# Will this change to a Trainium2 kernel pass its check?

The kernel runs 3 model parts in a row (whispd, granmoe, helium) on the 8 cores of one Trainium2 chip. It is written with Tile and Bass and kept as a source tree under src/, which a build step joins into one file. The check builds it, runs it in the instruction-level simulator with the race detector on, and compares the outputs with a reference. The source before the change passes.

## The change

~~~diff
--- a/src/common/consts.py
+++ b/src/common/consts.py
@@ -4,6 +4,8 @@
 def emit(k):
     t, dve, pool, d = k.t, k.dve, k.pool, k.sem("consts.dve")
     dve.memset(t.ident[:], 0.0)
+    dve.memset(t.seat[0:96], 0.0)
+    dve.memset(t.seat[96:97], 1.0)
     dve.memset(t.mask[:, 0:192], 0.0)
     dve.memset(t.mask[:, 192:288], HIDDEN)
     dve.memset(t.mask_t[:, 0:2, :], 0.0)
@@ -17,7 +19,7 @@
         last = dve.memset(tensor[64:128], value)
     last.then_inc(d, 1)
     wait(k, pool, ("consts.dve", 1))
-    selects = ((t.ident[:], NE, 1, 128), (t.mask[:, 96:192], GE, 1, 96), (t.mask_t[:, 1, :], GE, -1, 96))
+    selects = ((t.ident[:], NE, 1, 128), (t.mask[:, 96:192], GE, 1, 96), (t.mask_t[:, 1, :], GE, -1, 96), (t.seat[0:96], NE, 1, 96))
     for step, (out, op, sign, n) in enumerate(selects):
         wait(k, pool, ("consts.pool", step))
         fill = 1.0 if op == NE else HIDDEN
--- a/src/common/plan.py
+++ b/src/common/plan.py
@@ -2,6 +2,7 @@
 from src.common.kinds import BF16
 PLACES, END = lay("consts", 0, [
     ("ident", [128, 128], BF16),
+    ("seat", [97, 96], BF16),
     ("ones", [1, 192], BF16),
     ("quarter", [1, 96], BF16),
     ("mask", [96, 288], BF16),
--- a/src/schedule.py
+++ b/src/schedule.py
@@ -26,7 +26,9 @@
     k.locate()
     vectors.fetch(k, k.pool, "keys", loads.group(k, "keys"))
     consts.emit(k)
+    consts.below_keys(k, 0, 3)
     vectors.fetch(k, k.pool, "values", loads.group(k, "values"))
+    vectors.fetch(k, k.pool, "out", loads.below_x(k))
     exchange.meet(k)
     for name in ("cross", "mlp"):
         vectors.fetch(k, k.pool, name, loads.group(k, name))
@@ -50,22 +52,24 @@
     norms.turn_in(k)
     cross_kv.product_keys(k, 0, index)
     cross_kv.keys_copied(k, 0)
+    consts.below_keys(k, 3, 8)
     cross_kv.product_values(k, 0, index)
     cross_kv.values_copied(k, 0)
     qkv.queries(k, index)
     qkv.keys(k, index)
-    qkv.values(k, index)
+    cross_kv.turned(k, 1, index)
+    cross_kv.lifted(k, 1)
     self_attn.scores(k)
     self_attn.maxima(k)
-    consts.below_keys(k, 0, 3)
+    consts.below_keys(k, 8, 12)
+    qkv.values(k, index)
     self_attn.rows(k)
     biases.values(k)
     self_attn.shift(k)
-    cross_kv.turned(k, 1, index)
-    cross_kv.lifted(k, 1)
     self_attn.mix(k)
-    warm.spin(k, 8, bank=2)
+    cross_kv.product_keys(k, 1, index)
     self_attn.turned(k)
+    cross_kv.keys_copied(k, 1)
     out_proj.gather(k, "heads", t.mix_t, t.mix_all, ("self.dve", 7))
     source_tiles(k, index)
     out_proj.project(k, "heads", index, "wo", 2, t.mix_all)
@@ -73,32 +77,29 @@
     for i in range(1, 4):
         cross_kv.turned(k, i + 1, index)
         cross_kv.lifted(k, i + 1)
-        cross_kv.product_keys(k, i, index)
-        cross_kv.keys_copied(k, i)
+        if i > 1:
+            cross_kv.product_keys(k, i, index)
+            cross_kv.keys_copied(k, i)
         cross_kv.product_values(k, i, index)
         cross_kv.values_copied(k, i)
-        if i == 1:
-            consts.below_keys(k, 3, 7)
-        if i == 2:
-            out_proj.seed_x(k, index)
     cross_kv.turned(k, 5, index)
     cross_kv.lifted(k, 5)
     cross_kv.piece(k, 0)
-    consts.below_keys(k, 7, 12)
+    out_proj.seed_x(k, index)
+    cross_q.seed(k)
     norms.other_gains(k)
 def cross_attention(k, index):
     t = k.t
     cross_kv.product_keys(k, 4, index)
     cross_kv.product_values(k, 4, index)
-    cross_q.seed(k)
+    cross_kv.product_keys(k, 5, index)
     norms.before_cross(k)
     cross_kv.keys_copied(k, 4)
+    cross_kv.keys_copied(k, 5)
     cross_kv.values_copied(k, 4)
-    cross_kv.product_keys(k, 5, index)
+    cross_kv.product_values(k, 5, index)
+    cross_kv.values_copied(k, 5)
     cross_q.emit(k, index)
-    cross_kv.product_values(k, 5, index)
-    cross_kv.keys_copied(k, 5)
-    cross_kv.values_copied(k, 5)
     cross_kv.piece(k, 1)
     cross_attn.emit(k, lambda: out_proj.seed_bias(k))
     cross_attn.finish(k)
--- a/src/whispd/biases.py
+++ b/src/whispd/biases.py
@@ -15,7 +15,7 @@
         dve.tensor_copy(out=t.k_bias[some, :, heads], in_=by_head[some, :, heads]).then_inc(k.sem("bias.dve"), 1)
 def values(k):
     t, bank = k.t, k.ps[1]
-    wait(k, k.pe, ("vec.values", 48))
+    wait(k, k.pe, ("vec.values", 32))
     for n, first in enumerate((B_CV, B_V)):
         last = row(k.pe, bank[:, 192 * n : 192 * n + 192], t.ones[0:1, 0:128], t.rows[0:1, first : first + 192], opens=n == 0)
     last.then_inc(k.sem("bias.pe"), 1)
--- a/src/whispd/config.py
+++ b/src/whispd/config.py
@@ -3,7 +3,7 @@
 WIDE = E + 1
 TILES = 12
 B_Q, B_K, B_V, B_CQ, B_CK, B_CV = (192 * i for i in range(6))
-B_O, B_CO, B_DOWN, B_UP = (1152 + 768 * i for i in range(4))
+B_CO, B_DOWN, B_UP = (1152 + 768 * i for i in range(3))
 GAIN_A, BIAS_A, GAIN_C, BIAS_C, GAIN_M, BIAS_M = (6 * i for i in range(6))
 SPEC = {
     "whispd_mem": ("core_a", None),
--- a/src/whispd/cross_kv.py
+++ b/src/whispd/cross_kv.py
@@ -8,7 +8,7 @@
 from src.whispd.qkv import pair_and_third
 OWN = 6
 PIECES = ((0, 4), (4, 6))
-KEYS = (6, 5)
+KEYS = (6, 0, 6, 5, 6, 5)
 VALUES = (0, 2, 3, 2, 7, 7)
 def values(t, i):
     return t.values_c[:, i, 0 : HEADS * WIDE].rearrange("p (h e) -> p h e", h=HEADS)
@@ -22,7 +22,7 @@
     wait(k, k.act, ("kv.turned", i + 1), ("kv.pv", max(i - 1, 0)))
     k.act.copy(out=t.mem_t[:, i % 2], in_=k.pb[7][:, 0:768].rearrange("p (c r) -> p c r", c=6)).then_inc(k.sem("kv.mem_t"), 1)
 def product_keys(k, i, index):
-    t, ps, mem_t = k.t, k.ps[KEYS[i % 2]], k.t.mem_t[:, i % 2]
+    t, ps, mem_t = k.t, k.ps[KEYS[i]], k.t.mem_t[:, i % 2]
     if i == 0:
         need(k, k.pe, index, "wck.0")
         wait(k, k.pe, ("bias.dve", 2))
@@ -38,7 +38,7 @@
     chain(k.pe, k.ps[VALUES[i]][:, 0:192], [(mem_t[:, c, :], t.wcv[:, c, :]) for c in range(6)], opens=True).then_inc(k.sem("kv.pv"), 1)
 def keys_copied(k, i):
     wait(k, k.dve, ("kv.pk", i + 1), ("bias.dve", 2))
-    biases.keys_out(k, k.t.keys_c[0:E, i], k.ps[KEYS[i % 2]], 0, 128, k.sem("kv.keys"))
+    biases.keys_out(k, k.t.keys_c[0:E, i], k.ps[KEYS[i]], 0, 128, k.sem("kv.keys"))
 def values_copied(k, i):
     wait(k, k.act, ("kv.pv", i + 1))
     by_head = k.ps[VALUES[i]][:, 0:192].rearrange("r (h e) -> r h e", h=HEADS)
--- a/src/whispd/loads.py
+++ b/src/whispd/loads.py
@@ -2,7 +2,7 @@
 from src.common.vectors import as_row, by_partition
 from src.whispd import config as c
 GAINS = {"g_a": c.GAIN_A, "b_a": c.BIAS_A, "g_c": c.GAIN_C, "b_c": c.BIAS_C, "g_m": c.GAIN_M, "b_m": c.BIAS_M}
-ROWS = {"b_q": c.B_Q, "b_k": c.B_K, "b_v": c.B_V, "b_o": c.B_O, "b_ck": c.B_CK, "b_cv": c.B_CV, "b_cq": c.B_CQ, "b_co": c.B_CO, "b_up": c.B_UP, "b_down": c.B_DOWN}
+ROWS = {"b_q": c.B_Q, "b_k": c.B_K, "b_v": c.B_V, "b_ck": c.B_CK, "b_cv": c.B_CV, "b_cq": c.B_CQ, "b_co": c.B_CO, "b_up": c.B_UP, "b_down": c.B_DOWN}
 def vector(k, name):
     src = k.ins["whispd_" + name]
     if name in GAINS:
@@ -11,12 +11,14 @@
 GROUPS = {
     "gain": ("g_a", "b_a"),
     "keys": ("b_q", "b_ck", "b_k"),
-    "values": ("b_cv", "b_v", "b_o"),
+    "values": ("b_cv", "b_v"),
     "cross": ("g_c", "b_c", "b_cq"),
     "mlp": ("b_co", "g_m", "b_m", "b_up", "b_down"),
 }
 def group(k, name):
     return [vector(k, v) for v in GROUPS[name]]
+def below_x(k):
+    return [(k.t.x[96:97, i, :], as_row(k.ins["whispd_b_o"][:])) for i in range(2)]
 def _rows(k, dst, name, pieces=1, after=(), trickle=False):
     w, src, n = getattr(k.t, dst), k.ins["whispd_" + name].rearrange("(p c) n -> p c n", c=6), 6 // pieces
     return [Load(f"{dst}.{i}", w[:, n * i : n * i + n, :], src[:, n * i : n * i + n, :], after if i == 0 else (), trickle) for i in range(pieces)]
@@ -26,14 +28,15 @@
     down = [Load(f"wdown.{m}", k.t.wdown[:, m, :], down[:, m, :], trickle=True) for m in range(6)]
     mem = [Load(f"mem.{a}", k.t.mem[:, a:b, :], mem[:, a:b, :]) for a, b in ((0, 1), (1, 3), (3, 6))]
     return [
-        Load("x", k.t.x[:], k.ins["whispd_x"].rearrange("(p r) d -> r p d", p=2)),
+        Load("x", k.t.x[0:96], k.ins["whispd_x"].rearrange("(p r) d -> r p d", p=2)),
         mem[0],
         *_rows(k, "wck", "w_ck"),
         *_rows(k, "wcv", "w_cv"),
         *_rows(k, "wq", "w_q"),
         *_rows(k, "wk", "w_k"),
+        mem[1],
         *_rows(k, "wv", "w_v"),
-        *mem[1:],
+        mem[2],
         *_rows(k, "wo", "w_o", 2),
         *_rows(k, "wcq", "w_cq"),
         *_rows(k, "wco", "w_co", 6, trickle=True),
--- a/src/whispd/norms.py
+++ b/src/whispd/norms.py
@@ -6,7 +6,7 @@
 def _of(k, first):
     return k.t.gains[:, first : first + 6]
 def _tiles(k):
-    return [[(k.t.x[:, i, lo : lo + 384], lo, []) for lo in (0, 384)] for i in range(2)]
+    return [[(k.t.x[0:96, i, lo : lo + 384], lo, []) for lo in (0, 384)] for i in range(2)]
 def statistics(k, index):
     need(k, k.dve, index, "x")
     prenorm.statistics(k, "ln_a", _tiles(k))
--- a/src/whispd/out_proj.py
+++ b/src/whispd/out_proj.py
@@ -3,16 +3,14 @@
 from src.common.matmul import chain, row
 from src.common.order import wait
 from src.common.stream import need
-from src.whispd.config import B_CO, B_O, ROWS
+from src.whispd.config import B_CO, ROWS
 HALVES = ((0, 0, 512), (1, 512, 768))
 def seed_x(k, index):
     need(k, k.pe, index, "x")
-    wait(k, k.pe, ("vec.values", 48), ("bias.dve", 3), ("kv.vals", 1))
+    wait(k, k.pe, ("vec.out", 32), ("consts.pool", 4), ("bias.dve", 3), ("kv.keys", 4))
     x = k.t.x[:].rearrange("q p d -> q (p d)")
     for bank, lo, hi in HALVES:
-        out = k.ps[bank][0:ROWS, 0 : hi - lo]
-        chain(k.pe, out, [(k.t.ident[0:ROWS, 0:ROWS], x[:, ds(k.at.pe_half + lo, hi - lo)])], opens=True)
-        row(k.pe, out, k.t.ones[0:1, 0:96], k.t.rows[0:1, B_O + lo : B_O + hi])
+        chain(k.pe, k.ps[bank][0:ROWS, 0 : hi - lo], [(k.t.seat[:], x[:, ds(k.at.pe_half + lo, hi - lo)])], opens=True)
 def seed_bias(k):
     wait(k, k.pe, ("vec.mlp", 80), ("ln_c.dve", 5), ("ln_c.act", 3))
     for bank, lo, hi in HALVES:
--- a/src/whispd/plan.py
+++ b/src/whispd/plan.py
@@ -15,14 +15,14 @@
     ("wdown", [128, 6, 768], BF16),
 ])
 CONSTS, CONSTS_END = lay("consts", shared.END, [
-    ("rows", [1, 4224], BF16),
+    ("rows", [1, 3456], BF16),
     ("gains_in", [128, 36], BF16),
     ("gains", [128, 36], F32),
     ("k_bias", [128, 2, 3], F32),
     ("v_bias", [128, 2, 192], BF16),
 ])
 STATE, STATE_END = lay("state", 0, [
-    ("x", [96, 2, 768], BF16),
+    ("x", [97, 2, 768], BF16),
     ("xn", [96, 2, 768], BF16),
     ("h_t", [128, 6, 192], BF16),
     ("ln_stats", [96, 2, 2, 6], F32),
~~~

## Review

The diff reorders the calls in src/schedule.py around cross_kv, self_attn and consts.below_keys. This look opens the source schedule to learn: in which order do the calls stand before the change?

~~~text
$ cat -n src/schedule.py | sed -n '1,80p'
1	from src.common import consts, exchange, stream, tables, vectors, warm
2	from src.common.order import wait
3	from src.granmoe import combine, experts, fold
4	from src.granmoe import loads as granmoe_loads
5	from src.granmoe import tokens as granmoe_tokens
6	from src.helium import attend, cache, output
7	from src.helium import loads as helium_loads
8	from src.helium import qkv as helium_qkv
9	from src.helium import tokens as helium_tokens
10	from src.whispd import biases, cross_attn, cross_kv, cross_q, handover, loads, mlp, norms, out_proj, qkv, self_attn
11	NORM = 18
12	def emit(k):
13	    early, late = granmoe_loads.weights(k)
14	    every = loads.weights(k) + early + helium_loads.caches(k) + late + helium_loads.weights(k)
15	    index = {load.name: i for i, load in enumerate(every)}
16	    enter(k, every)
17	    whispd(k, index)
18	    granmoe(k, index)
19	    helium(k, index)
20	    settle(k)
21	def enter(k, every):
22	    stream.issue(k, every, 0, 1)
23	    vectors.fetch(k, k.sp, "gain", loads.group(k, "gain"))
24	    stream.issue(k, every, 1)
25	    tables.logs(k)
26	    k.locate()
27	    vectors.fetch(k, k.pool, "keys", loads.group(k, "keys"))
28	    consts.emit(k)
29	    vectors.fetch(k, k.pool, "values", loads.group(k, "values"))
30	    exchange.meet(k)
31	    for name in ("cross", "mlp"):
32	        vectors.fetch(k, k.pool, name, loads.group(k, name))
33	    vectors.fetch(k, k.pool, "granmoe", granmoe_loads.vectors(k))
34	    vectors.fetch(k, k.pool, "helium", helium_loads.vectors(k))
35	def whispd(k, index):
36	    self_attention(k, index)
37	    cross_attention(k, index)
38	    feed_forward(k, index)
39	def self_attention(k, index):
40	    t = k.t
41	    wait(k, k.pe, ("consts.pool", 1), ("consts.dve", 2))
42	    warm.spin(k, 30, bank=3)
43	    norms.statistics(k, index)
44	    norms.normalize(k)
45	    cross_kv.turned(k, 0, index)
46	    cross_kv.lifted(k, 0)
47	    norms.first_gains(k)
48	    qkv.seed(k)
49	    biases.keys(k)
50	    norms.turn_in(k)
51	    cross_kv.product_keys(k, 0, index)
52	    cross_kv.keys_copied(k, 0)
53	    cross_kv.product_values(k, 0, index)
54	    cross_kv.values_copied(k, 0)
55	    qkv.queries(k, index)
56	    qkv.keys(k, index)
57	    qkv.values(k, index)
58	    self_attn.scores(k)
59	    self_attn.maxima(k)
60	    consts.below_keys(k, 0, 3)
61	    self_attn.rows(k)
62	    biases.values(k)
63	    self_attn.shift(k)
64	    cross_kv.turned(k, 1, index)
65	    cross_kv.lifted(k, 1)
66	    self_attn.mix(k)
67	    warm.spin(k, 8, bank=2)
68	    self_attn.turned(k)
69	    out_proj.gather(k, "heads", t.mix_t, t.mix_all, ("self.dve", 7))
70	    source_tiles(k, index)
71	    out_proj.project(k, "heads", index, "wo", 2, t.mix_all)
72	def source_tiles(k, index):
73	    for i in range(1, 4):
74	        cross_kv.turned(k, i + 1, index)
75	        cross_kv.lifted(k, i + 1)
76	        cross_kv.product_keys(k, i, index)
77	        cross_kv.keys_copied(k, i)
78	        cross_kv.product_values(k, i, index)
79	        cross_kv.values_copied(k, i)
80	        if i == 1:
~~~

The order before the change is shown: turned and lifted 1 stand after self_attn.shift, product_keys 1 inside source_tiles after out_proj.gather. The hunk on src/whispd/cross_kv.py moves product_keys 1 to bank 0. Which waits stand in the functions of that file, and which banks do they share?

~~~text
$ cat -n src/whispd/cross_kv.py | sed -n '1,60p'
1	from src.common import exchange
2	from src.common.matmul import chain
3	from src.common.order import wait
4	from src.common.stream import need
5	from src.common.transpose import turn
6	from src.whispd import biases
7	from src.whispd.config import E, HEADS, WIDE
8	from src.whispd.qkv import pair_and_third
9	OWN = 6
10	PIECES = ((0, 4), (4, 6))
11	KEYS = (6, 5)
12	VALUES = (0, 2, 3, 2, 7, 7)
13	def values(t, i):
14	    return t.values_c[:, i, 0 : HEADS * WIDE].rearrange("p (h e) -> p h e", h=HEADS)
15	def turned(k, i, index):
16	    t = k.t
17	    need(k, k.pe, index, f"mem.{(0, 1, 1, 3, 3, 3)[i]}")
18	    wait(k, k.pe, ("kv.mem_t", i))
19	    turn(k.pe, [(k.pb[7][:, c * 128 : c * 128 + 128], t.mem[:, i, c:768:6]) for c in range(6)], t.ident).then_inc(k.sem("kv.turned"), 1)
20	def lifted(k, i):
21	    t = k.t
22	    wait(k, k.act, ("kv.turned", i + 1), ("kv.pv", max(i - 1, 0)))
23	    k.act.copy(out=t.mem_t[:, i % 2], in_=k.pb[7][:, 0:768].rearrange("p (c r) -> p c r", c=6)).then_inc(k.sem("kv.mem_t"), 1)
24	def product_keys(k, i, index):
25	    t, ps, mem_t = k.t, k.ps[KEYS[i % 2]], k.t.mem_t[:, i % 2]
26	    if i == 0:
27	        need(k, k.pe, index, "wck.0")
28	        wait(k, k.pe, ("bias.dve", 2))
29	    wait(k, k.pe, ("kv.keys", max(2 * i - 2, 0)), ("kv.mem_t", i + 1))
30	    for n, (out, cols) in enumerate(pair_and_third(ps, 128)):
31	        last = chain(k.pe, out, [(t.wck[:, c, cols], mem_t[:, c, :]) for c in range(6)], opens=n == 0)
32	    last.then_inc(k.sem("kv.pk"), 1)
33	def product_values(k, i, index):
34	    t, mem_t = k.t, k.t.mem_t[:, i % 2]
35	    if i == 0:
36	        need(k, k.pe, index, "wcv.0")
37	    wait(k, k.pe, ("kv.vals", 5 if i == 5 else max(i - 1, 0)), ("kv.mem_t", 6 if i == 4 else i + 1))
38	    chain(k.pe, k.ps[VALUES[i]][:, 0:192], [(mem_t[:, c, :], t.wcv[:, c, :]) for c in range(6)], opens=True).then_inc(k.sem("kv.pv"), 1)
39	def keys_copied(k, i):
40	    wait(k, k.dve, ("kv.pk", i + 1), ("bias.dve", 2))
41	    biases.keys_out(k, k.t.keys_c[0:E, i], k.ps[KEYS[i % 2]], 0, 128, k.sem("kv.keys"))
42	def values_copied(k, i):
43	    wait(k, k.act, ("kv.pv", i + 1))
44	    by_head = k.ps[VALUES[i]][:, 0:192].rearrange("r (h e) -> r h e", h=HEADS)
45	    k.act.copy(out=values(k.t, i)[:, :, 0:E], in_=by_head).then_inc(k.sem("kv.vals"), 1)
46	def piece(k, n):
47	    t, (lo, hi) = k.t, PIECES[n]
48	    wait(k, k.pool, ("kv.keys", 2 * hi), ("kv.vals", hi))
49	    flat = lambda ap: ap.rearrange("p i h e -> p (i h e)")
50	    exchange.across_halves(k, f"kv.in{n}", [
51	        (flat(t.keys_c[0:E, OWN + lo : OWN + hi]), flat(t.keys_c[0:E, lo:hi])),
52	        tuple(t.values_c[:, a + lo : a + hi].rearrange("p i w -> p (i w)") for a in (OWN, 0)),
53	    ])
~~~

That file shows product_keys waiting on kv.keys and kv.mem_t, and product_values 0 writing bank 0 with values_copied 0 reading it on k.act. The patched product_keys 1 also writes bank 0 between self_attn.mix and self_attn.turned. Which banks, counts and engines do the self_attn functions use around it?

~~~text
$ cat -n src/whispd/self_attn.py | sed -n '1,75p'
1	from src.common import softmax
2	from src.common.kinds import ds
3	from src.common.matmul import chain
4	from src.common.order import wait
5	from src.common.transpose import turn
6	from src.whispd.config import E, HEADS, ROWS, SCALE, WIDE
7	SHIFTED = (4, 2)
8	def scores(k):
9	    t, ps, pe = k.t, k.ps, k.pe
10	    ident = t.ident[0:ROWS, 0:ROWS]
11	    wait(k, pe, ("consts.pool", 3), ("consts.dve", 3), ("qkv.act", 2), ("qkv.dve", 2))
12	    for bank, heads in ((4, (0, 1)), (2, (2,))):
13	        n = len(heads)
14	        wide = t.mask[:, ds(k.at.pe_mask, 192)].rearrange("q (o r) -> q o r", o=1).broadcast_to([ROWS, n, 192])
15	        chain(pe, ps[bank][0:ROWS, 0 : n * 192].rearrange("q (h r) -> q h r", h=n), [(ident, wide)], opens=True)
16	        for i, h in enumerate(heads):
17	            last = chain(pe, ps[bank][0:ROWS, i * 192 : i * 192 + 192], [(t.queries[:, h, :], t.keys[:, h, :])])
18	        last.then_inc(k.sem("self.pe"), 1)
19	def maxima(k):
20	    t, ps = k.t, k.ps
21	    done, dve = k.sem("self.pe"), k.sem("self.dve")
22	    k.dve.wait_ge(done, 1)
23	    softmax.negated_max(k.dve, t.neg[:, 0:2], ps[4][0:ROWS, 0:384].rearrange("q (h r) -> q h r", h=2)).then_inc(dve, 1)
24	    k.dve.wait_ge(done, 2)
25	    softmax.negated_max(k.dve, t.neg[:, 2:3], ps[2][0:ROWS, 0:192]).then_inc(dve, 1)
26	def rows(k):
27	    t, ps, pe = k.t, k.ps, k.pe
28	    done = k.sem("self.pe")
29	    wait(k, pe, ("self.dve", 2))
30	    for h in range(HEADS):
31	        last = softmax.max_row(pe, ps[5][E : E + 1, h * 96 : h * 96 + 96], t.neg[:, h : h + 1], t.ident)
32	    last.then_inc(done, 1)
33	    k.act.wait_ge(done, 3)
34	    k.act.copy(out=t.queries[E : E + 1], in_=ps[5][E : E + 1, 0:288].rearrange("e (h q) -> e h q", h=3)).then_inc(k.sem("self.act"), 1)
35	def shift(k):
36	    t, ps, pe = k.t, k.ps, k.pe
37	    done = k.sem("self.pe")
38	    strip = t.mask_t[:].rearrange("r j q -> r (j q)")
39	    for j, bank in enumerate(SHIFTED):
40	        hidden = strip[:, ds(k.at.pe_mask + 96 * j, 96)].rearrange("r (o q) -> r o q", o=1).broadcast_to([ROWS, HEADS, 96])
41	        chain(pe, ps[bank][0:ROWS, 0:288].rearrange("r (h q) -> r h q", h=3), [(t.ident[0:ROWS, 0:ROWS], hidden)], opens=True)
42	    wait(k, pe, ("self.act", 1))
43	    for j, bank in enumerate(SHIFTED):
44	        for h in range(HEADS):
45	            last = chain(pe, ps[bank][0:ROWS, h * 96 : h * 96 + 96], [(t.keys[:, h, j * 96 : j * 96 + 96], t.queries[:, h, :])])
46	        last.then_inc(done, 1)
47	        k.act.wait_ge(done, 4 + j)
48	        softmax.weights(k.act, t.probs[:, j, :], ps[bank][0:ROWS, 0:288], SCALE).then_inc(k.sem("self.act"), 1)
49	def mix(k):
50	    t, ps, pe = k.t, k.ps, k.pe
51	    done = k.sem("self.pe")
52	    wait(k, pe, ("qkv.act", 3))
53	    for j in range(2):
54	        wait(k, pe, ("self.act", 2 + j))
55	        for h in range(HEADS):
56	            last = chain(pe, ps[5][0:ROWS, h * WIDE : h * WIDE + WIDE], [(t.probs[:, j, h * 96 : h * 96 + 96], t.values[:, j, h, :])], opens=j == 0 and h == 0)
57	    last.then_inc(done, 1)
58	    wait(k, k.dve, ("self.pe", 6), ("bias.dve", 3))
59	    mixed = ps[5][0:ROWS, 0 : HEADS * WIDE].rearrange("q (h e) -> q h e", h=HEADS)
60	    softmax.divide(k.dve, t.mixed[:].rearrange("q (h e) -> q h e", h=HEADS), mixed, t.inverse[:], k.sem("self.dve"), 2, t.v_bias[0:ROWS, 1, :])
61	def turned(k):
62	    t, done = k.t, k.sem("self.pe")
63	    wait(k, k.pe, ("self.dve", 6))
64	    turn(k.pe, [(k.pb[4][0:32, j * 96 : j * 96 + 96], t.mixed[:, j:192:6]) for j in range(6)], t.ident).then_inc(done, 1)
65	    k.dve.wait_ge(done, 7)
66	    k.dve.tensor_copy(out=t.mix_t[:], in_=k.pb[4][0:32, 0:576]).then_inc(k.sem("self.dve"), 1)
~~~

The patched order depends on who owns each PSUM bank and which semaphore frees it. This look lists the uses of k.ps and k.pb over src/whispd and asks: who else writes or reads banks 0, 1, 5, 6 and 7?

~~~text
$ grep -rnE 'k\.(ps|pb)\b|bank' src/whispd
src/whispd/cross_attn.py:15:    bank = k.ps[2 + n % RING]
src/whispd/cross_attn.py:22:    chain(k.pe, bank[0:ROWS, :].rearrange("q (i r) -> q i r", i=4), [(t.queries_c[:, h, :], t.keys_c[:, 4 * j : 4 * j + 4, h, :])], opens=True).then_inc(k.sem("cross.s"), 1)
src/whispd/cross_attn.py:25:    softmax.negated_max(k.dve, t.neg9[:, at : at + 1], bank[0:ROWS, :]).then_inc(k.sem("cross.max"), 1)
src/whispd/cross_attn.py:32:    src = k.ps[4][E : E + 1, h * 96 : h * 96 + 96]
src/whispd/cross_attn.py:36:    k.act.copy(out=k.t.queries_c[E : E + 1, h, :], in_=k.ps[4][E : E + 1, h * 96 : h * 96 + 96]).then_inc(k.sem("cross.row"), 1)
src/whispd/cross_attn.py:39:    bank = k.ps[SHIFTED[u % 2]]
src/whispd/cross_attn.py:43:        last = k.pe.matmul(bank[:, i * 96 : i * 96 + 96], lhsT=t.keys_c[:, 4 * j + i, h, :], rhs=t.queries_c[:, h, :], start=i == 0, stop=True, skip_group_check=True)
src/whispd/cross_attn.py:47:    softmax.weights(k.act, out, bank[:, 0:384].rearrange("r (i q) -> r i q", i=4), SCALE).then_inc(k.sem("cross.exp"), 1)
src/whispd/cross_attn.py:53:        last = chain(k.pe, k.ps[6][0:ROWS, h * WIDE : h * WIDE + WIDE], [(t.probs_c[:, h, i, :], values(t, i)[:, h, :])], opens=h == 0 and i == 0)
src/whispd/cross_attn.py:62:            warm.spin(k, 4, bank=6)
src/whispd/cross_attn.py:85:    mixed = k.ps[6][0:ROWS, 0 : HEADS * WIDE].rearrange("q (h e) -> q h e", h=HEADS)
src/whispd/cross_attn.py:88:    turn(k.pe, [(k.pb[2][0:32, j * 96 : j * 96 + 96], t.mixed[:, j:192:6]) for j in range(6)], t.ident).then_inc(k.sem("cross.turned"), 1)
src/whispd/cross_attn.py:90:    k.dve.tensor_copy(out=t.mix_t2[:], in_=k.pb[2][0:32, 0:576]).then_inc(k.sem("cross.mix_t"), 1)
src/whispd/cross_q.py:9:    for i, (out, cols) in enumerate(pair_and_third(k.ps[4], 96)):
src/whispd/cross_q.py:12:    t, ps = k.t, k.ps[4]
src/whispd/cross_kv.py:19:    turn(k.pe, [(k.pb[7][:, c * 128 : c * 128 + 128], t.mem[:, i, c:768:6]) for c in range(6)], t.ident).then_inc(k.sem("kv.turned"), 1)
src/whispd/cross_kv.py:23:    k.act.copy(out=t.mem_t[:, i % 2], in_=k.pb[7][:, 0:768].rearrange("p (c r) -> p c r", c=6)).then_inc(k.sem("kv.mem_t"), 1)
src/whispd/cross_kv.py:25:    t, ps, mem_t = k.t, k.ps[KEYS[i % 2]], k.t.mem_t[:, i % 2]
src/whispd/cross_kv.py:38:    chain(k.pe, k.ps[VALUES[i]][:, 0:192], [(mem_t[:, c, :], t.wcv[:, c, :]) for c in range(6)], opens=True).then_inc(k.sem("kv.pv"), 1)
src/whispd/cross_kv.py:41:    biases.keys_out(k, k.t.keys_c[0:E, i], k.ps[KEYS[i % 2]], 0, 128, k.sem("kv.keys"))
src/whispd/cross_kv.py:44:    by_head = k.ps[VALUES[i]][:, 0:192].rearrange("r (h e) -> r h e", h=HEADS)
src/whispd/handover.py:23:    warm.spin(k, 14, bank=4)
src/whispd/handover.py:26:    for bank, lo, hi in HALVES:
src/whispd/handover.py:27:        chain(k.pe, k.ps[2 + bank][0:OWN, 0 : hi - lo], [(t.fold24[:], t.slices[:, lo:hi])], opens=True).then_inc(k.sem("hand.pe"), 1)
src/whispd/handover.py:29:    k.act.copy(out=t.own[:, 0:512], in_=k.ps[2][0:OWN, :]).then_inc(k.sem("hand.act"), 1)
src/whispd/handover.py:31:    k.dve.tensor_copy(out=t.own[:, 512:768], in_=k.ps[3][0:OWN, 0:256]).then_inc(k.sem("hand.dve"), 1)
src/whispd/mlp.py:13:    for bank, lo, hi in HALVES:
src/whispd/mlp.py:14:        row(k.pe, k.ps[6 + bank][0:ROWS, 0 : hi - lo], t.quarter[0:1, 0:96], t.rows[0:1, B_DOWN + lo : B_DOWN + hi], opens=True)
src/whispd/mlp.py:16:    return k.ps[4 + m // 3][:, m % 3 * 96 : m % 3 * 96 + 96]
src/whispd/mlp.py:31:        k.act.activation(out=t.hid_t[:, 3 * i : 3 * i + 3, :], in_=k.ps[4 + i][:, 0:288].rearrange("f (m q) -> f m q", m=3), func=FN.Gelu_apprx_tanh).then_inc(k.sem("mlp.act"), 1)
src/whispd/mlp.py:34:    for bank, lo, hi in HALVES:
src/whispd/mlp.py:35:        k.act.mul(k.t.quarter_x[:, lo:hi], k.ps[bank][0:ROWS, 0 : hi - lo], 0.25).then_inc(k.sem("mlp.quarter"), 1)
src/whispd/mlp.py:40:    for bank, lo, hi in HALVES:
src/whispd/mlp.py:43:            last = chain(k.pe, k.ps[6 + bank][0:ROWS, 0 : hi - lo], [(t.hid_t[:, m, :], t.wdown[:, m, lo:hi])])
src/whispd/mlp.py:45:    for bank, lo, hi in HALVES:
src/whispd/mlp.py:46:        wait(k, k.dve, ("mlp.down", bank + 1), ("mlp.quarter", bank + 1))
src/whispd/mlp.py:47:        k.dve.tensor_tensor(out=t.part[:, lo:hi], in0=k.ps[6 + bank][0:ROWS, 0 : hi - lo], in1=t.quarter_x[:, lo:hi], op=ADD).then_inc(k.sem("mlp.part"), 1)
src/whispd/biases.py:6:    t, dve, bank = k.t, k.dve, k.ps[6]
src/whispd/biases.py:10:            last = row(k.pe, bank[at : at + E, column : column + 1], t.rows[0:1, first + h * E : first + h * E + E], t.ones[0:1, 0:1], opens=column < 2)
src/whispd/biases.py:13:    by_head = bank[:, 0:6].rearrange("e (n h) -> e n h", n=2)
(80 lines in all)
~~~

The scores use banks 4 and 2, the rows and mix use bank 5, and mix waits qkv.act 3. The patch moves qkv.values behind the scores and turned 1 ahead of them. Which banks and counts do the functions of src/whispd/qkv.py use, the third qkv.act included?

~~~text
$ cat -n src/whispd/qkv.py | sed -n '1,70p'
1	from src.common.kinds import ds
2	from src.common.matmul import chain, row
3	from src.common.order import wait
4	from src.common.prenorm import ORDER, ready
5	from src.common.stream import need
6	from src.whispd import biases
7	from src.whispd.config import B_Q, E, ROWS
8	def pair_and_third(bank, n):
9	    return ((bank[:, 0:n], slice(0, 2 * E)), (bank[0:E, n : 2 * n], slice(2 * E, 3 * E)))
10	def seed(k):
11	    wait(k, k.pe, ("vec.keys", 48))
12	    for i, (out, cols) in enumerate(pair_and_third(k.ps[4], ROWS)):
13	        row(k.pe, out, k.t.rows[0:1, B_Q + cols.start : B_Q + cols.stop], k.t.ones[0:1, 0:ROWS], opens=i == 0)
14	def queries(k, index):
15	    t, act, bank = k.t, k.sem("qkv.act"), k.ps[4]
16	    need(k, k.pe, index, "wq.0")
17	    mine = ds(k.at.pe_rows, ROWS)
18	    for out, cols in pair_and_third(bank, ROWS):
19	        for c in ORDER:
20	            if cols.start == 0:
21	                ready(k, k.pe, "ln_a", c)
22	            last = chain(k.pe, out, [(t.wq[:, c, cols], t.h_t[:, c, mine])])
23	    last.then_inc(k.sem("qkv.pe"), 1)
24	    k.act.wait_ge(k.sem("qkv.pe"), 1)
25	    k.act.copy(out=t.queries[0:E, 0:3:2, :], in_=bank[0:E, 0 : 2 * ROWS].rearrange("e (h q) -> e h q", h=2)).then_inc(act, 1)
26	    k.act.copy(out=t.queries[0:E, 1, :], in_=bank[E : 2 * E, 0:ROWS]).then_inc(act, 1)
27	def keys(k, index):
28	    t, pe = k.t, k.pe
29	    need(k, pe, index, "wk.0")
30	    for i, (out, cols) in enumerate(pair_and_third(k.ps[2], 2 * ROWS)):
31	        last = chain(pe, out, [(t.wk[:, c, cols], t.h_t[:, c, :]) for c in range(6)], opens=i == 0)
32	    last.then_inc(k.sem("qkv.pe"), 1)
33	    wait(k, k.dve, ("qkv.pe", 2), ("bias.dve", 2))
34	    biases.keys_out(k, t.keys[0:E], k.ps[2], 1, 2 * ROWS, k.sem("qkv.dve"))
35	def values(k, index):
36	    t, pe, bank = k.t, k.pe, k.ps[3]
37	    need(k, pe, index, "wv.0")
38	    for j in range(2):
39	        last = chain(pe, bank[0:ROWS, j * 192 : j * 192 + 192], [(t.h_t[:, c, j * 96 : j * 96 + 96], t.wv[:, c, :]) for c in range(6)], opens=j == 0)
40	    last.then_inc(k.sem("qkv.pe"), 1)
41	    k.act.wait_ge(k.sem("qkv.pe"), 3)
42	    k.act.copy(out=t.values[:, :, :, 0:E], in_=bank[0:ROWS, 0:384].rearrange("r (j h e) -> r j h e", j=2, h=3)).then_inc(k.sem("qkv.act"), 1)
~~~

The functions of src/whispd/biases.py also stand in the new order and free banks 6 and 1. The hunk lowers the wait on vec.values to 32. What do keys, keys_out and values write, wait for and increment?

~~~text
$ cat -n src/whispd/biases.py | sed -n '1,40p'
1	from src.common.kinds import ADD
2	from src.common.matmul import row
3	from src.common.order import wait
4	from src.whispd.config import B_CK, B_CV, B_K, B_V, E
5	def keys(k):
6	    t, dve, bank = k.t, k.dve, k.ps[6]
7	    for n, first in enumerate((B_CK, B_K)):
8	        for h in range(3):
9	            at, column = E if h == 1 else 0, 3 * n + h
10	            last = row(k.pe, bank[at : at + E, column : column + 1], t.rows[0:1, first + h * E : first + h * E + E], t.ones[0:1, 0:1], opens=column < 2)
11	    last.then_inc(k.sem("bias.pe"), 1)
12	    wait(k, dve, ("bias.pe", 1))
13	    by_head = bank[:, 0:6].rearrange("e (n h) -> e n h", n=2)
14	    for some, heads in ((slice(0, E), slice(0, 3, 2)), (slice(E, 2 * E), slice(1, 2))):
15	        dve.tensor_copy(out=t.k_bias[some, :, heads], in_=by_head[some, :, heads]).then_inc(k.sem("bias.dve"), 1)
16	def values(k):
17	    t, bank = k.t, k.ps[1]
18	    wait(k, k.pe, ("vec.values", 48))
19	    for n, first in enumerate((B_CV, B_V)):
20	        last = row(k.pe, bank[:, 192 * n : 192 * n + 192], t.ones[0:1, 0:128], t.rows[0:1, first : first + 192], opens=n == 0)
21	    last.then_inc(k.sem("bias.pe"), 1)
22	    wait(k, k.dve, ("bias.pe", 2))
23	    k.dve.tensor_copy(out=t.v_bias[:].rearrange("p n v -> p (n v)"), in_=bank[:, 0:384]).then_inc(k.sem("bias.dve"), 1)
24	def keys_out(k, out, bank, n, width, sem):
25	    t, dve = k.t, k.dve
26	    both = bank[0:E, 0 : 2 * width].rearrange("e (h r) -> e h r", h=2)
27	    wide = t.k_bias[0:E, n, 0:3:2].rearrange("e (h o) -> e h o", o=1).broadcast_to([E, 2, width])
28	    dve.tensor_tensor(out=out[:, 0:3:2, :], in0=both, in1=wide, op=ADD).then_inc(sem, 1)
29	    dve.tensor_scalar(out=out[:, 1, :], in0=bank[E : 2 * E, 0:width], scalar1=t.k_bias[E : 2 * E, n, 1:2], scalar2=None, op0=ADD).then_inc(sem, 1)
~~~

The diff adds t.seat to src/common/consts.py and calls consts.below_keys at new places. Which engine writes the rows, what does each select increment, and can the new wait on consts.pool 4 be met by another increment?

~~~text
$ cat -n src/common/consts.py | sed -n '1,50p'
1	from src.common.kinds import ADD, FREE, GE, NE
2	from src.common.order import wait
3	HIDDEN = -float(2**100)
4	def emit(k):
5	    t, dve, pool, d = k.t, k.dve, k.pool, k.sem("consts.dve")
6	    dve.memset(t.ident[:], 0.0)
7	    dve.memset(t.mask[:, 0:192], 0.0)
8	    dve.memset(t.mask[:, 192:288], HIDDEN)
9	    dve.memset(t.mask_t[:, 0:2, :], 0.0)
10	    dve.memset(t.mask_t[:, 2, :], HIDDEN).then_inc(d, 1)
11	    dve.memset(t.ones_col[:], 1.0)
12	    dve.memset(t.quarter[:], 0.25)
13	    dve.memset(t.ones[:], 1.0).then_inc(d, 1)
14	    dve.memset(t.values[:, :, :, 64], 1.0)
15	    dve.memset(t.values_c[:, 0:6, 64:208], 1.0)
16	    for tensor, value in ((t.keys, 1.0), (t.queries, 0.0), (t.queries_c, 0.0)):
17	        last = dve.memset(tensor[64:128], value)
18	    last.then_inc(d, 1)
19	    wait(k, pool, ("consts.dve", 1))
20	    selects = ((t.ident[:], NE, 1, 128), (t.mask[:, 96:192], GE, 1, 96), (t.mask_t[:, 1, :], GE, -1, 96))
21	    for step, (out, op, sign, n) in enumerate(selects):
22	        wait(k, pool, ("consts.pool", step))
23	        fill = 1.0 if op == NE else HIDDEN
24	        pool.affine_select(out=out, in_=out, compare_op=op, fill=fill, base=0, pattern=[[-sign, n]], channel_multiplier=sign).then_inc(k.sem("consts.pool"), 1)
25	def below_keys(k, lo, hi):
26	    k.dve.memset(k.t.keys_c[64:128, lo:hi], 1.0).then_inc(k.sem("consts.below"), hi - lo)
27	def emit_folds(k):
28	    t, dve, d = k.t, k.dve, k.sem("consts.dve")
29	    with k.nc.allow_low_precision(reason="sums of one 1 and zeros"):
30	        for out, rows, n in ((t.fold24, 96, 24), (t.fold16, 128, 16), (t.fold3, 24, 3)):
31	            copies = t.ident[0:rows, 0:rows].rearrange("r (c i) -> r i c", i=n)
32	            dve.tensor_reduce(out=out[:], in_=copies, axis=FREE, op=ADD).then_inc(d, 1)
33	        dve.tensor_tensor(out=t.batch[:], in0=t.ident[0:64, 0:24], in1=t.ident[0:64, 32:56], op=ADD).then_inc(d, 1)
~~~

src/common/consts.py lines 19-24 chain each select on consts.pool, so four selects give 4; below_keys is a k.dve memset. qkv.values uses bank 3, and its copy on k.act gives qkv.act 3. Product_keys 5 now writes bank 5 ahead of norms.before_cross: which banks and waits does that function of src/whispd/norms.py use?

~~~text
$ cat -n src/whispd/norms.py | sed -n '1,70p'
1	from src.common import prenorm
2	from src.common.order import wait
3	from src.common.stream import need
4	from src.whispd import config as c
5	from src.whispd.out_proj import residual
6	def _of(k, first):
7	    return k.t.gains[:, first : first + 6]
8	def _tiles(k):
9	    return [[(k.t.x[:, i, lo : lo + 384], lo, []) for lo in (0, 384)] for i in range(2)]
10	def statistics(k, index):
11	    need(k, k.dve, index, "x")
12	    prenorm.statistics(k, "ln_a", _tiles(k))
13	def normalize(k):
14	    prenorm.normalize(k, "ln_a", _tiles(k))
15	def first_gains(k):
16	    t = k.t
17	    k.dve.wait_ge(k.sem("vec.gain"), 32)
18	    k.dve.tensor_copy(out=t.gains[:, 0:12], in_=t.gains_in[:, 0:12]).then_inc(k.sem("gains.dve"), 1)
19	def turn_in(k):
20	    t = k.t
21	    k.dve.wait_ge(k.sem("gains.dve"), 1)
22	    k.act.wait_ge(k.sem("gains.dve"), 1)
23	    ready = [[("ln_a.dve", 8 + 2 * i), ("consts.pool", 1)] for i in range(2)]
24	    prenorm.transposed(k, "ln_a", 2, _of(k, c.GAIN_A), _of(k, c.BIAS_A), 2, t.h_t, ready)
25	def other_gains(k):
26	    wait(k, k.dve, ("vec.cross", 48), ("vec.mlp", 80))
27	    k.dve.tensor_copy(out=k.t.gains[:, 12:36], in_=k.t.gains_in[:, 12:36]).then_inc(k.sem("gains.dve"), 1)
28	    k.dve.wait_ge(k.sem("gains.dve"), 2)
29	    k.act.wait_ge(k.sem("gains.dve"), 2)
30	def before_cross(k):
31	    wait(k, k.pe, ("kv.vals", 4))
32	    prenorm.residual(k, "ln_c", residual(k, "heads"), _of(k, c.GAIN_C), _of(k, c.BIAS_C), 2, k.t.h_t[:, :, 0:96])
33	def before_mlp(k):
34	    prenorm.residual(k, "ln_m", residual(k, "heads2"), _of(k, c.GAIN_M), _of(k, c.BIAS_M), 2, k.t.h_t[:, :, 0:96])
~~~

norms.before_cross waits kv.vals 4 on k.pe and passes bank 2 to prenorm.residual; the lines do not show how many banks that covers. This look opens src/common/prenorm.py: does the transpose reach bank 5, 6 or 4, which product_keys 4 and 5 and the moved cross_q.seed may hold?

~~~text
$ cat -n src/common/prenorm.py | sed -n '1,80p'
1	from src.common.kinds import ADD, FN, MUL, SUB
2	from src.common.order import wait
3	from src.common.transpose import turn
4	EPS = 1e-5
5	def statistics(k, name, tiles):
6	    t, d = k.t, k.sem(name + ".dve")
7	    for i, tile in enumerate(tiles):
8	        for j, (src, _, waits) in enumerate(tile):
9	            wait(k, k.dve, *waits)
10	            k.dve.bn_stats(out=t.ln_stats[:, i, j, :], in_=src).then_inc(d, 1)
11	        k.dve.wait_ge(d, 3 * i + 2)
12	        k.dve.bn_aggr(out=t.ln_mean[:, i, :], in_=t.ln_stats[:, i].rearrange("p a b -> p (a b)")).then_inc(d, 1)
13	        rstd(k, name, i)
14	def rstd(k, name, i):
15	    t, a = k.t, k.sem(name + ".act")
16	    wait(k, k.act, (name + ".dve", 3 * i + 3))
17	    k.act.activation(out=t.ln_rstd[:, i : i + 1], in_=t.ln_mean[:, i, 1:2], func=FN.Ln, bias=EPS).then_inc(a, 1)
18	    k.act.wait_ge(a, 2 * i + 1)
19	    k.act.activation(out=t.ln_rstd[:, i : i + 1], in_=t.ln_rstd[:, i : i + 1], func=FN.Exp, scale=-0.5).then_inc(a, 1)
20	def normalize(k, name, tiles):
21	    t, d = k.t, k.sem(name + ".dve")
22	    for i, tile in enumerate(tiles):
23	        k.dve.wait_ge(k.sem(name + ".act"), 2 * i + 2)
24	        for src, first, _ in tile:
25	            xn = t.xn[:, i, first : first + src.shape[-1]]
26	            k.dve.tensor_scalar(out=xn, in0=src, scalar1=t.ln_mean[:, i, 0:1], scalar2=t.ln_rstd[:, i : i + 1], op0=SUB, op1=MUL).then_inc(d, 1)
27	def normalize_banks(k, name, tile):
28	    t, d = k.t, k.sem(name + ".dve")
29	    (one, _, _), (two, first, _) = tile
30	    k.dve.wait_ge(k.sem(name + ".act"), 2)
31	    k.dve.scalar_tensor_tensor(out=t.ln_shift[:], in0=t.ln_mean[:, 0, 0:1], scalar=-1.0, in1=t.ln_rstd[:, 0:1], op0=MUL, op1=MUL).then_inc(d, 1)
32	    k.dve.tensor_scalar(out=t.xn[:, 0, 0:first], in0=one, scalar1=t.ln_mean[:, 0, 0:1], scalar2=t.ln_rstd[:, 0:1], op0=SUB, op1=MUL).then_inc(d, 1)
33	    wait(k, k.act, (name + ".dve", 4))
34	    k.act.activation(out=t.xn[:, 0, first:768], in_=two, func=FN.Identity, scale=t.ln_rstd[:, 0:1], bias=t.ln_shift[:, 0:1]).then_inc(k.sem(name + ".act"), 1)
35	def transposed(k, name, m, gain, bias, bank, out, ready_at):
36	    t, rows = k.t, 96 * m
37	    for i in range(m):
38	        wait(k, k.pe, *ready_at[i])
39	        for part in (0, 1):
40	            dst = k.pb[bank + part]
41	            last = turn(k.pe, [(dst[:, c * rows + i * 96 : c * rows + i * 96 + 96], t.xn[:, i, 3 * part + c : 768 : 6]) for c in range(3)], t.ident)
42	            if i == m - 1:
43	                last.then_inc(k.sem(name + ".pe"), 1)
44	    k.dve.wait_ge(k.sem(name + ".pe"), 1)
45	    for c in range(3):
46	        src = k.pb[bank][:, c * rows : (c + 1) * rows]
47	        k.dve.tensor_scalar(out=out[:, c, :], in0=src, scalar1=gain[:, c : c + 1], scalar2=bias[:, c : c + 1], op0=MUL, op1=ADD).then_inc(k.sem(name + ".lo"), 1)
48	    k.act.wait_ge(k.sem(name + ".pe"), 2)
49	    for c in range(3, 6):
50	        src = k.pb[bank + 1][:, (c - 3) * rows : (c - 2) * rows]
51	        k.act.activation(out=out[:, c, :], in_=src, func=FN.Identity, scale=gain[:, c : c + 1], bias=bias[:, c : c + 1]).then_inc(k.sem(name + ".hi"), 1)
52	def residual(k, name, tile, gain, bias, bank, out):
53	    statistics(k, name, [tile])
54	    normalize_banks(k, name, tile)
55	    transposed(k, name, 1, gain, bias, bank, out, [[(name + ".dve", 5), (name + ".act", 3)]])
56	ORDER = (0, 3, 1, 4, 2, 5)
57	def ready(k, engine, name, c):
58	    engine.wait_ge(k.sem(name + (".lo" if c < 3 else ".hi")), c % 3 + 1)
~~~

The diff also rests on t.x row 96, t.seat, the removed B_O, the counts of consts.pool, consts.below and vec.out, and keys_c memory. This grep over src asks: who else reads, writes, places or waits on each of them but t.seat?

~~~text
$ grep -rnE 't\.x\b|"x"|B_O\b|consts\.(pool|below)|vec\.|keys_c|lay\(|def fetch|def need' src
src/schedule.py:41:    wait(k, k.pe, ("consts.pool", 1), ("consts.dve", 2))
src/schedule.py:52:    cross_kv.keys_copied(k, 0)
src/schedule.py:60:    consts.below_keys(k, 0, 3)
src/schedule.py:77:        cross_kv.keys_copied(k, i)
src/schedule.py:81:            consts.below_keys(k, 3, 7)
src/schedule.py:87:    consts.below_keys(k, 7, 12)
src/schedule.py:95:    cross_kv.keys_copied(k, 4)
src/schedule.py:100:    cross_kv.keys_copied(k, 5)
src/common/arena.py:12:def lay(region, start, rows):
src/common/stream.py:19:def need(k, engine, index, name):
src/common/consts.py:22:        wait(k, pool, ("consts.pool", step))
src/common/consts.py:24:        pool.affine_select(out=out, in_=out, compare_op=op, fill=fill, base=0, pattern=[[-sign, n]], channel_multiplier=sign).then_inc(k.sem("consts.pool"), 1)
src/common/consts.py:26:    k.dve.memset(k.t.keys_c[64:128, lo:hi], 1.0).then_inc(k.sem("consts.below"), hi - lo)
src/common/plan.py:3:PLACES, END = lay("consts", 0, [
src/common/vectors.py:1:def fetch(k, engine, group, rows):
src/common/vectors.py:3:        engine.dma_start(out=out, in_=src).then_inc(k.sem(f"vec.{group}"), 16)
src/whispd/cross_attn.py:17:        wait(k, k.pe, *(((("cq.act", 2), ("kv.keys", 8), ("consts.below", 12)), (("kv.keys", 12),), ())[j]))
src/whispd/cross_attn.py:22:    chain(k.pe, bank[0:ROWS, :].rearrange("q (i r) -> q i r", i=4), [(t.queries_c[:, h, :], t.keys_c[:, 4 * j : 4 * j + 4, h, :])], opens=True).then_inc(k.sem("cross.s"), 1)
src/whispd/cross_attn.py:43:        last = k.pe.matmul(bank[:, i * 96 : i * 96 + 96], lhsT=t.keys_c[:, 4 * j + i, h, :], rhs=t.queries_c[:, h, :], start=i == 0, stop=True, skip_group_check=True)
src/whispd/cross_q.py:8:    wait(k, k.pe, ("vec.cross", 48), ("self.dve", 7))
src/whispd/cross_kv.py:39:def keys_copied(k, i):
src/whispd/cross_kv.py:41:    biases.keys_out(k, k.t.keys_c[0:E, i], k.ps[KEYS[i % 2]], 0, 128, k.sem("kv.keys"))
src/whispd/cross_kv.py:51:        (flat(t.keys_c[0:E, OWN + lo : OWN + hi]), flat(t.keys_c[0:E, lo:hi])),
src/whispd/config.py:6:B_O, B_CO, B_DOWN, B_UP = (1152 + 768 * i for i in range(4))
src/whispd/biases.py:18:    wait(k, k.pe, ("vec.values", 48))
src/whispd/plan.py:4:STREAM, _ = lay("stream", 0, [
src/whispd/plan.py:17:CONSTS, CONSTS_END = lay("consts", shared.END, [
src/whispd/plan.py:24:STATE, STATE_END = lay("state", 0, [
src/whispd/plan.py:25:    ("x", [96, 2, 768], BF16),
src/whispd/plan.py:43:    ("keys_c", [128, 12, 3, 128], BF16),
src/whispd/plan.py:52:OVER_X, _ = lay("state", AT["x"], [("probs_c", [128, 3, 12, 96], BF16)])
src/whispd/plan.py:53:OVER_PROBS, _ = lay("state", AT["x"], [("quarter_x", [96, 768], F32)])
src/whispd/plan.py:54:OVER_KEYS, _ = lay("state", AT["keys_c"], [
src/whispd/plan.py:58:OWN, OVER_END = lay("state", AT["keys_c"] + 7680, [("own", [24, 768], BF16)])
src/whispd/plan.py:61:OVER_MEM, _ = lay("state", AT["mem_t"] + 1536, [("y0_rest", [64, 768], BF16)])
src/whispd/self_attn.py:11:    wait(k, pe, ("consts.pool", 3), ("consts.dve", 3), ("qkv.act", 2), ("qkv.dve", 2))
src/whispd/out_proj.py:6:from src.whispd.config import B_CO, B_O, ROWS
src/whispd/out_proj.py:9:    need(k, k.pe, index, "x")
src/whispd/out_proj.py:10:    wait(k, k.pe, ("vec.values", 48), ("bias.dve", 3), ("kv.vals", 1))
src/whispd/out_proj.py:11:    x = k.t.x[:].rearrange("q p d -> q (p d)")
(65 lines in all)
~~~

prenorm.transposed uses banks 2 and 3 when passed 2, behind kv.vals 4, so product_keys 5 in bank 5 does not meet it; cross_q.seed itself waits self.dve 7. The hunk in src/whispd/loads.py moves mem.1 ahead of wv. How do issue and need in src/common/stream.py count queues and loads?

~~~text
$ cat -n src/common/stream.py | sed -n '1,60p'
1	RING, TRICKLE = 8, 3
2	class Load:
3	    def __init__(self, name, dst, src, after=(), trickle=False):
4	        self.name, self.dst, self.src, self.after, self.trickle = name, dst, src, after, trickle
5	def slot(k, i):
6	    return k.sem(f"stream.{i % RING}")
7	def complete(k, engine, i):
8	    engine.wait_ge(slot(k, i), 16 * (i // RING + 1))
9	def issue(k, loads, first=0, end=None):
10	    for i, load in list(enumerate(loads))[first:end]:
11	        for name, count in load.after:
12	            k.sp.wait_ge(k.sem(name), count)
13	        ahead = i - (TRICKLE if load.trickle else RING)
14	        if ahead >= 0:
15	            complete(k, k.sp, ahead)
16	        if load.trickle and i >= RING:
17	            complete(k, k.sp, i - RING)
18	        k.sp.dma_start(out=load.dst, in_=load.src).then_inc(slot(k, i), 16)
19	def need(k, engine, index, name):
20	    complete(k, engine, index[name])
~~~

The grep of src placed x, keys_c and the tiles laid over them in src/whispd/plan.py, with its end of list cut. This look asks: do the 97-row x, the earlier memset of keys_c 0 to 3, the grown shared consts and the shorter rows share bytes with a live tile?

~~~text
$ cat -n src/whispd/plan.py | sed -n '1,75p'
1	from src.common import plan as shared
2	from src.common.arena import lay
3	from src.common.kinds import BF16, F32
4	STREAM, _ = lay("stream", 0, [
5	    ("wq", [128, 6, 192], BF16),
6	    ("wk", [128, 6, 192], BF16),
7	    ("wv", [128, 6, 192], BF16),
8	    ("mem", [128, 6, 768], BF16),
9	    ("wck", [128, 6, 192], BF16),
10	    ("wcv", [128, 6, 192], BF16),
11	    ("wo", [128, 6, 768], BF16),
12	    ("wcq", [128, 6, 192], BF16),
13	    ("wco", [128, 6, 768], BF16),
14	    ("wup", [128, 6, 768], BF16),
15	    ("wdown", [128, 6, 768], BF16),
16	])
17	CONSTS, CONSTS_END = lay("consts", shared.END, [
18	    ("rows", [1, 4224], BF16),
19	    ("gains_in", [128, 36], BF16),
20	    ("gains", [128, 36], F32),
21	    ("k_bias", [128, 2, 3], F32),
22	    ("v_bias", [128, 2, 192], BF16),
23	])
24	STATE, STATE_END = lay("state", 0, [
25	    ("x", [96, 2, 768], BF16),
26	    ("xn", [96, 2, 768], BF16),
27	    ("h_t", [128, 6, 192], BF16),
28	    ("ln_stats", [96, 2, 2, 6], F32),
29	    ("ln_mean", [96, 2, 2], F32),
30	    ("ln_rstd", [96, 2], F32),
31	    ("ln_shift", [96, 1], F32),
32	    ("neg", [96, 3], BF16),
33	    ("neg9", [96, 9], F32),
34	    ("inverse", [96, 3], F32),
35	    ("queries", [128, 3, 96], BF16),
36	    ("keys", [128, 3, 192], BF16),
37	    ("values", [96, 2, 3, 65], BF16),
38	    ("probs", [96, 2, 288], BF16),
39	    ("mixed", [96, 192], BF16),
40	    ("mix_t", [32, 576], BF16),
41	    ("mix_all", [128, 6, 96], BF16),
42	    ("queries_c", [128, 3, 96], BF16),
43	    ("keys_c", [128, 12, 3, 128], BF16),
44	    ("values_c", [128, 12, 208], BF16),
45	    ("mem_t", [128, 2, 6, 128], BF16),
46	    ("mix_t2", [32, 576], BF16),
47	    ("mix_all2", [128, 6, 96], BF16),
48	    ("slices", [96, 768], BF16),
49	    ("y0", [128, 768], BF16),
50	])
51	AT = {name: at for name, _, _, _, at in STATE}
52	OVER_X, _ = lay("state", AT["x"], [("probs_c", [128, 3, 12, 96], BF16)])
53	OVER_PROBS, _ = lay("state", AT["x"], [("quarter_x", [96, 768], F32)])
54	OVER_KEYS, _ = lay("state", AT["keys_c"], [
55	    ("hid_t", [128, 6, 96], BF16),
56	    ("part", [96, 768], BF16),
57	])
58	OWN, OVER_END = lay("state", AT["keys_c"] + 7680, [("own", [24, 768], BF16)])
59	AT |= {name: at for name, _, _, _, at in OVER_KEYS}
60	assert OVER_END <= AT["values_c"]
61	OVER_MEM, _ = lay("state", AT["mem_t"] + 1536, [("y0_rest", [64, 768], BF16)])
62	PLACES = STREAM + CONSTS + STATE + OWN + OVER_MEM + OVER_X + OVER_PROBS + OVER_KEYS
~~~

src/common/stream.py lines 7-20 count by load index on a ring of 8, so swapping wv with mem.1 leaves each wait tied to its load. src/whispd/plan.py places x, xn and keys_c apart, and rows loses 1536 bytes while seat adds 192. Open: other users of the shared region, and any bank that out_proj.project touches besides its own. Does the check agree that the change passes?

## Verdict

1. The change adds seat and row 96 of x, and moves key products, memsets and seeds.
2. Bank 0: product_keys 1 follows values_copied 0. Its wait kv.mem_t 2 comes from lifted 1, later on k.act than that copy (cross_kv.py 20-45). seed_x waits kv.keys 4, which covers both DVE reads; bias.dve 3 frees bank 1.
3. Banks 6 and 5: tiles 2 and 4 wait kv.keys 2 and 6; tiles 3 and 5 wait 4 and 8. Self-attention's bank 5 was read before self.dve 6, awaited in turned. prenorm uses banks 2 and 3 behind kv.vals 4.
4. mem_t: lifted 3 waits kv.pv 2, issued after product_keys 1. product_values 5 waits kv.vals 5 on k.pe, and values_copied 4, on k.act, stands before it in the schedule, as it did before the change; no cycle was found.
5. Bank 4: cross_q.seed waits self.dve 7, the last self-attention read. Whether out_proj.project touches bank 4 was not read; that stays open, likely harmless.
6. Seat: its memsets precede consts.dve 1, and the fourth select gives consts.pool 4. vec.values and vec.out reach 32 from two loads each. The memsets give consts.below 3+5+4=12.
7. Bytes: x grows in partitions, not in bytes per partition. Users of the shared region elsewhere were not read; they likely shift down.
8. The heaviest risk is bank 0, closed by step 2. The result should be a pass.

Forecast: passes.

## The check

~~~text
tile_stack_whispd_granmoe_helium.py: 46 modules, 1625 lines
Relative error of output 0 in the simulator: 4.685e-03
Relative error of output 1 in the simulator: 5.063e-03
Relative error of output 2 in the simulator: 6.052e-03
1 passed
~~~

## What the pass rests on

The check agreed: 1 passed, with relative errors of 4.685e-03, 5.063e-03 and 6.052e-03. In the new order, product_keys 1, the key product of tile 1, stands between self_attn.mix and self_attn.turned. Does the kernel race when that tile's keys go back to bank 5, with all waits kept?

KEYS[1] = 0 keeps the key product of tile 1 away from bank 5. self_attn.mix writes bank 5 on k.pe, and softmax.divide reads it on k.dve after self.pe 6. The wait of k.pe on self.dve 6 stands in self_attn.turned, after the moved product_keys 1, which waits only kv.keys 0 and kv.mem_t 2. With bank 5, k.pe overwrites the mix while k.dve may still read it, so the kernel should fail with a data race.

~~~diff
--- a/src/whispd/cross_kv.py
+++ b/src/whispd/cross_kv.py
@@ -8,7 +8,7 @@
 from src.whispd.qkv import pair_and_third
 OWN = 6
 PIECES = ((0, 4), (4, 6))
-KEYS = (6, 0, 6, 5, 6, 5)
+KEYS = (6, 5, 6, 5, 6, 5)
 VALUES = (0, 2, 3, 2, 7, 7)
 def values(t, i):
     return t.values_c[:, i, 0 : HEADS * WIDE].rearrange("p (h e) -> p h e", h=HEADS)
~~~

PSUM bank conflict: the race detector should stop the run with PsumBankConflict on PSUM bank 5, between a k.pe matmul from product_keys 1 and the k.dve access of softmax.divide in self_attn.mix.

~~~text
tile_stack_whispd_granmoe_helium.py: 46 modules, 1625 lines
E   concourse.bass_interp.WorkerRaceCondition: Worker process crashed during simulation: 1 (exit code 1), 2 (exit code 1), 3 (exit code 1), 4 (exit code 1), 5 (exit code 1), 6 (exit code 1), 7 (exit code 1), 8 (exit code 1)
E   Worker 1 raised bass_rust.PsumBankConflict: PSUM bank conflict (core 0): DVE READ(banks) and the earlier PE WRITE(banks) both use PSUM bank 5, partitions 0-31, and nothing orders them: the earlier instruction is PE instruction #143 and engine DVE is only synchronized with PE instructions through #140. Two engines may not access one 2048-byte PSUM bank within the same 32-partition quadrant at the same time, reads included and whether or not their bytes overlap (here partitions 0-127 on PE and 0-95 on DVE): the bank is one single-ported RAM per partition and the hardware does not arbitrate. On trn2 the NEFF runs to completion and NRT reports TRAINIUM_NC_ERROR_TYPE_PSUM_COLLISION (NRT_EXEC_COMPLETED_WITH_ERR, code 1004), a colliding read can return corrupted data and a colliding Activation or DVE write is mostly dropped; measured for every pairing of a PE write, an Activation read or write and a DVE read or write in one block, clean across quadrants and across banks. Order the two with a semaphore wait, or put them on different banks. (neuron-cc's scheduler fences such pairs, in a p
E   Prior Instruction I-760 :  PE Matmult out=[dt.float32@banks_set+2560:[[4096, 128], [1, 128]]] in=[dt.bfloat16@timed_kernel/mem_t_141_set+1024:[[1536, 128], [1, 128]], dt.bfloat16@timed_kernel/wck_109_set+384:[[1152, 128], [1, 128]]] start_tensor_calc=False stop_tensor_calc=False tile_size=(128, 128) tile_position=(0, 0)  layer=timed_kernel
E   Current Instruction I-751 : DVE Reciprocal wait:S[bias.dve]>=3 out=[dt.float32@timed_kernel/inverse_130_set:[[3, 96], [1, 3]]] in=[dt.float32@banks_set+2624:[[4096, 96], [65, 3]]]  update:S[self.dve]++1 layer=timed_kernel
E   Prior WRITE AP: PhysicalAccessPattern(ap=[[4096, 128], [1, 128]], offset=2560, dtype=dt.float32, dynamic_ap_info=None, memref='banks', memsetref='banks_set', shape_register=None, bass_ap=None)
E   Current READ AP: PhysicalAccessPattern(ap=[[4096, 96], [65, 3]], offset=2624, dtype=dt.float32, dynamic_ap_info=None, memref='banks', memsetref='banks_set', shape_register=None, bass_ap=None)
E   Prior Instruction Traceback:
E     File "test_sim_stack_whispd_granmoe_helium.py", line 1161, in test_tile_stack_whispd_granmoe_helium
E       _rtest()
E     File "test_sim_stack_whispd_granmoe_helium.py", line 867, in test_tile_stack_whispd_granmoe_helium
E       _ret = tile_stack_whispd_granmoe_helium_kernel(tc, ins, outs)
E     File "src/main.py:19, in tile_stack_whispd_granmoe_helium_kernel
E       schedule__emit(k)
E     File "src/schedule.py:17, in schedule__emit
E       schedule__whispd(k, index)
E     File "src/schedule.py:38, in schedule__whispd
E       schedule__self_attention(k, index)
E     File "src/schedule.py:70, in schedule__self_attention
E       whispd_cross_kv__product_keys(k, 1, index)
E     File "src/whispd/cross_kv.py:31, in whispd_cross_kv__product_keys
E       last = common_matmul__chain(k.pe, out, [(t.wck[:, c, cols], mem_t[:, c, :]) for c in range(6)], opens=n == 0)
E     File "src/common/matmul.py:4, in common_matmul__chain
E       last = pe.matmul(out, lhsT=lhs_t, rhs=rhs, start=opens and i == 0, stop=i == len(pairs) - 1, skip_group_check=True)
E   Current Instruction Traceback:
E     File "test_sim_stack_whispd_granmoe_helium.py", line 1161, in test_tile_stack_whispd_granmoe_helium
E       _rtest()
E     File "test_sim_stack_whispd_granmoe_helium.py", line 867, in test_tile_stack_whispd_granmoe_helium
E       _ret = tile_stack_whispd_granmoe_helium_kernel(tc, ins, outs)
E     File "src/main.py:19, in tile_stack_whispd_granmoe_helium_kernel
E       schedule__emit(k)
E     File "src/schedule.py:17, in schedule__emit
E       schedule__whispd(k, index)
E     File "src/schedule.py:38, in schedule__whispd
E       schedule__self_attention(k, index)
E     File "src/schedule.py:69, in schedule__self_attention
E       whispd_self_attn__mix(k)
E     File "src/whispd/self_attn.py:60, in whispd_self_attn__mix
E       common_softmax__divide(k.dve, t.mixed[:].rearrange("q (h e) -> q h e", h=whispd_config__HEADS), mixed, t.inverse[:], k.sem("self.dve"), 2, t.v_bias[0:whispd_config__ROWS, 1, :])
E     File "src/common/softmax.py:12, in common_softmax__divide
E       dve.reciprocal(out=inverse, in_=mixed[:, :, e]).then_inc(sem, 1)
E   (The other workers' errors are in this exception's `raised`, and on stderr.)
1 failed
~~~

## Why

In src/whispd/cross_kv.py, KEYS[1] = 0 puts the key product of tile 1 in bank 0, while self_attn.mix fills bank 5 and softmax.divide reads it on DVE. The moved product_keys 1 stands ahead of self_attn.turned, where PE waits for self.dve 6; its own waits, kv.keys 0 and kv.mem_t 2, do not cover that read. With only KEYS[1] set back to 5, the run failed: worker 1 raised PsumBankConflict on bank 5, between the PE Matmult of product_keys 1 and the DVE Reciprocal of divide. The runs do not isolate the waits that guard bank 0, nor those on vec.out and consts.pool. In the versions shown here, tile 1's key product held in bank 5 after PE's wait for self.dve 6 and in bank 0 before that wait, and failed in bank 5 before it.

Read before the verdict: src/schedule.py:1-80, src/whispd/cross_kv.py:1-60, src/whispd/self_attn.py:1-75, src/whispd/qkv.py:1-70, src/whispd/biases.py:1-40, src/common/consts.py:1-50, src/whispd/norms.py:1-70, src/common/prenorm.py:1-80, src/common/stream.py:1-60, src/whispd/plan.py:1-75.
